# Will this change to a Trainium2 kernel pass its check?

The kernel runs 3 model parts in a row (w2v, aftf, olmo1) on the 8 cores of one Trainium2 chip. It is written with Tile and Bass and kept as a source tree under src/, which a build step joins into one file. The check builds it, runs it in the instruction-level simulator with the race detector on, and compares the outputs with a reference. The source before the change passes.

## The change

~~~diff
--- a/src/aftf/plan.py
+++ b/src/aftf/plan.py
@@ -6,8 +6,8 @@
     "wq2": (22 * KB, (128, 8, 128), BF16, 6, 10),
     "wk2": (24 * KB, (128, 8, 128), BF16, 6, 10),
     "wv2": (20 * KB, (128, 8, 128), BF16, 6, 10),
-    "wup2": (26 * KB, (128, 8, 512), BF16, 3, 14),
-    "wdn2": (34 * KB, (128, 4, 1024), BF16, 6, 14),
+    "wup2": (26 * KB, (128, 8, 512), BF16, 12, 14),
+    "wdn2": (34 * KB, (128, 4, 1024), BF16, 12, 14),
     "wo2": (165 * KB, (128, 8, 1024), BF16, 9, 12),
     "x1_s": (123 * KB + 512, (128, 8, 64), BF16, 8, 10),
     "x1_d": (135 * KB, (128, 8, 512), BF16, 7, 10),
--- a/src/common/project.py
+++ b/src/common/project.py
@@ -39,7 +39,7 @@
     with section(K, "bias_" + p.x) as s:
         s.pool.tick(K.nc.gpsimd.tensor_tensor(out=x[:, :], in0=x[:, :], in1=after[0 : p.T, :], op=ALU.add))
         s.last(s.pool, x, after)
-def columns(K, p):
+def columns(K, p, loads=()):
     nc, a, T = K.nc, K.A, p.T
     z, h, vec = a[p.z], a[p.h], a[p.vec]
     with section(K, "columns_" + p.h) as s:
@@ -48,7 +48,10 @@
             for i, k in enumerate(chunks):
                 x = z[p.at : p.at + T, :].rearrange("p (f k) -> p f k", k=8)[:, :, k]
                 step = nc.tensor.transpose(ps[:, T * i : T * i + T], x, a["ident"][p.at : p.at + T, p.at : p.at + T])
-            clock.wait(s.pe.tick(step))
+            full = s.pe.tick(step)
+            clock.wait(full)
+            if half:
+                K.stream.put(K, s, loads, full)
             for i, k in enumerate(chunks):
                 g, b = vec[:, p.gain + k : p.gain + k + 1], vec[:, p.bias + k : p.bias + k + 1]
                 out, in_ = h[:, k, :], ps[:, T * i : T * i + T]
--- a/src/olmo1/fold.py
+++ b/src/olmo1/fold.py
@@ -1,38 +1,19 @@
 from src.common.section import section
 from src.common.types import ALU
-class Fold:
-    def __init__(self, K, c):
-        self.K, self.c, self.i, self.scaled, self.added = K, c, 0, [], []
-        self.todo = [(w, k) for w in ("up", "gate") for k in range(8)]
-    def into(self, s):
-        self.s = s
-    def step(self):
-        if self.i < len(self.todo):
-            self.scaled.append(self.scale(*self.todo[self.i]))
-        if 0 < self.i <= len(self.todo):
-            self.add(*self.todo[self.i - 1])
-        self.i += 1
-    def scale(self, w, k):
-        s, a, nc = self.s, self.K.A, self.K.nc
-        high, g, t = a[f"{w}{self.c}1"], a["vec3"], a[f"ft{self.c}{self.i % 3}"]
-        s.last(s.dve, high, g, t)
-        s.dve.wait(*self.added[-2:-1])
-        return s.dve.tick(nc.vector.tensor_scalar(out=t[:, :], in0=high[:, k, :], scalar1=g[:, 8 + k : 9 + k], scalar2=None, op0=ALU.mult))
-    def add(self, w, k):
-        s, a, nc = self.s, self.K.A, self.K.nc
-        low, g, t = a[f"{w}{self.c}0"], a["vec3"], a[f"ft{self.c}{(self.i - 1) % 3}"]
-        s.dve.wait(self.scaled[self.i - 1])
-        s.last(s.dve, low, g, t)
-        w_, gain = low[:, k, :], g[:, k : k + 1]
-        step = nc.vector.scalar_tensor_tensor(out=w_, in0=w_, scalar=gain, in1=t[:, :], op0=ALU.mult, op1=ALU.add)
-        self.added.append(s.dve.tick(step))
-def steps(K, fold, n=None):
-    left = len(fold.todo) + 1 - fold.i
-    n = left if n is None else min(n, left)
-    if not n:
-        return
-    with section(K, f"fold{fold.c}{fold.i}") as s:
-        fold.into(s)
-        for _ in range(n):
-            fold.step()
+def run(K, w, half):
+    nc, a, added = K.nc, K.A, []
+    low, high, g = a[f"{w}_l{half}"], a[f"{w}_h{half}"], a["vec3"]
+    def scale(i):
+        k, t = 4 * half + i, a[f"ft{i % 2}"]
+        s.dve.wait(*added[i - 2 : i - 1] if i > 1 else ())
+        return s.dve.tick(nc.vector.tensor_scalar(out=t[:, :], in0=high[:, i, :], scalar1=g[:, 8 + k : 9 + k], scalar2=None, op0=ALU.mult))
+    with section(K, f"fold_{w}{half}") as s:
+        scaled = scale(0)
+        for i in range(4):
+            then = scale(i + 1) if i < 3 else None
+            s.dve.wait(scaled)
+            x, gain = low[:, i, :], g[:, 4 * half + i : 4 * half + i + 1]
+            added.append(s.dve.tick(nc.vector.scalar_tensor_tensor(out=x, in0=x, scalar=gain, in1=a[f"ft{i % 2}"][:, :], op0=ALU.mult, op1=ALU.add)))
+            scaled = then
+        s.last(s.dve, low, high, g, a["ft0"], a["ft1"])
 
--- a/src/olmo1/gateup.py
+++ b/src/olmo1/gateup.py
@@ -9,8 +9,8 @@
             ps, sg = a.pair[j], a[f"sg{j}"]
             for i, w in enumerate(("gate", "up")):
                 for c in range(8):
-                    piece = a[f"{w}{half}0"]
-                    lhsT = piece[:, c, :].rearrange("p (m j) -> p m j", j=4)[:, :, 2 * (q % 2) + j]
+                    piece = a[f"{w}_l{c // 4}"]
+                    lhsT = piece[:, c % 4, 512 * half : 512 * half + 512].rearrange("p (m j) -> p m j", j=4)[:, :, 2 * (q % 2) + j]
                     s.last(s.pe, piece)
                     step = nc.tensor.matmul(ps[:, i, 0:256], lhsT=lhsT, rhs=z[:, :, 32 * c : 32 * c + 32], start=c == 0, stop=c == 7)
                 full = s.pe.tick(step)
--- a/src/olmo1/load.py
+++ b/src/olmo1/load.py
@@ -6,9 +6,10 @@
 def gate_up(K, *names):
     loads = []
     for n in names:
-        c, h, src = int(n[-2]), int(n[-1]), K.ins["olmo1_w_" + n[:-2]]
-        rows = src[1024 * h : 1024 * h + 1024, 512 * c : 512 * c + 512]
-        loads.append((K.A[n], K.A[n][:, :, :], rows.rearrange("(p k) n -> p k n", k=8)))
+        w, h, k = n[:-3], "lh".index(n[-2]), 4 * int(n[-1])
+        rows = K.ins["olmo1_w_" + w][1024 * h : 1024 * h + 1024, :].rearrange("(p k) n -> p k n", k=8)
+        for c in range(k, k + 4, 2):
+            loads.append((K.A[n], K.A[n][:, c - k : c - k + 2, :], rows[:, c : c + 2, :]))
     return loads
 def down(K, *names):
     loads = []
--- a/src/olmo1/plan.py
+++ b/src/olmo1/plan.py
@@ -1,13 +1,11 @@
 from src.common.types import BF16, F32
 KB = 1024
-AT = {"gate00": 0, "gate01": 8, "up00": 46, "up01": 54, "gate10": 16, "gate11": 86, "up10": 8, "up11": 54}
-SPAN = {"gate00": (3, 15), "up00": (3, 15), "gate01": (3, 6), "up01": (3, 6), "gate10": (13, 16), "up10": (8, 16), "gate11": (13, 16), "up11": (8, 16)}
+AT = {"gate_l0": (0, 3, 16), "gate_l1": (8, 4, 16), "up_l0": (46, 3, 16), "up_l1": (54, 3, 16), "up_h0": (26, 3, 6), "up_h1": (34, 6, 6), "gate_h0": (26, 9, 11), "gate_h1": (86, 13, 15)}
 DOWN = {"dn00": (70, 13), "dn01": (78, 13), "dn10": (165, 16), "dn11": (26, 16)}
 PLAN = {
-    **{n: (o * KB, (128, 8, 512), BF16, *SPAN[n]) for n, o in AT.items()},
+    **{n: (o * KB, (128, 4, 1024), BF16, since, until) for n, (o, since, until) in AT.items()},
     **{n: (o * KB, (128, 2, 2048), BF16, since, 17) for n, (o, since) in DOWN.items()},
-    **{f"ft0{i}": ((16 + i) * KB, (128, 512), BF16, 6, 12) for i in range(3)},
-    **{f"ft1{i}": ((102 + i) * KB, (128, 512), BF16, 9, 16) for i in range(3)},
+    **{f"ft{i}": ((16 + 2 * i) * KB, (128, 1024), BF16, 6, 15) for i in range(2)},
     "z3_s": (67 * KB, (128, 8, 32), BF16, 15, 16),
     "z3_d": (135 * KB, (128, 8, 256), BF16, 11, 16),
     **{f"hid3_s{q}": ((62 + q) * KB, (128, 2, 256), BF16, 16, 17) for q in range(4)},
--- a/src/schedule.py
+++ b/src/schedule.py
@@ -38,7 +38,7 @@
         rest = qkv.Rest(K, load.project(K) + load.kept(K) + load.up(K) + load.down(K) + load.after(K) + olmo1_load.vectors(K))
         attend.steps(K, both, 12, rest, head=lambda s: w2v_enter.tiles(K, s))
         scatter(K, "mixA_d", "mixA_s")
-        attend.steps(K, both, 3, rest, kept=attend.FLIPS, loads={0: aftf_load.up(K) + olmo1_load.gate_up(K, "up00", "up01")})
+        attend.steps(K, both, 3, rest, kept=attend.FLIPS, loads={0: olmo1_load.gate_up(K, "up_l0", "up_h0", "up_l1", "gate_l0")})
         project.matmuls(K, A)
         project.statistics(K, A)
         aftf_load.columns(K)
@@ -49,8 +49,9 @@
         project.bias(K, A)
         tables.load(K, ACTF.Gelu_apprx_tanh)
         olmo1_load.cast(K)
-        mlp.run(K, A, range(4), range(4), dve=False, loads=olmo1_load.gate_up(K, "gate00", "gate01") + aftf_load.early(K) + aftf_load.positions(K) + aftf_load.after(K))
-        olmo1_fold.steps(K, olmo1_fold.Fold(K, 0))
+        mlp.run(K, A, range(4), range(4), dve=False, loads=olmo1_load.gate_up(K, "up_h1", "gate_l1") + aftf_load.early(K) + aftf_load.positions(K) + aftf_load.after(K))
+        olmo1_fold.run(K, "up", 0)
+        olmo1_fold.run(K, "up", 1)
         scatter(K, "pA_d0", "pA_s0")
         mlp.run(K, A, downs=range(4, 8), dve=False)
         pA = scatter(K, "pA_d1", "pA_s1", later=True)
@@ -72,11 +73,12 @@
         x1()
         gather(K, "hB_d", "hB_s")
         project.bias(K, B)
-        mix.run(K, aftf_load.late(K)[1:])
+        mix.run(K)
         scatter(K, "mix2_d", "mix2_s")
         tables.load(K, ACTF.Gelu_apprx_tanh)
-        mlp.run(K, B, (0, 1))
-        project.matmuls(K, P, aftf_load.down(K) + olmo1_load.gate_up(K, "up11"))
+        olmo1_fold.run(K, "gate", 0)
+        mlp.run(K, B, (0, 1), loads=aftf_load.late(K)[1:])
+        project.matmuls(K, P, aftf_load.up(K) + aftf_load.down(K))
         project.statistics(K, P)
         project.norm(K, P)
         mlp.run(K, B, (2,))
@@ -87,12 +89,13 @@
         mlp.run(K, B, (3,), (0, 1), dve=False)
     with exchange.round_of(K, 7, "p2_0_d0", "p2_0_d1", "z3_d", "pB_d0", "pB_d1", "y0_root", "y1_root0"):
         stores.send_stripes(K, a["y0_root"], w2v.A.stripes, a["yA"])
-        mlp.run(K, C, range(4), range(4), loads=olmo1_load.gate_up(K, "gate10"))
+        mlp.run(K, C, range(4), range(4), loads=olmo1_load.gate_up(K, "gate_h1"))
         scatter(K, "p2_0_d0", "p2_0_s0")
         mlp.run(K, C, downs=range(4, 8))
         scatter(K, "p2_0_d1", "p2_0_s1")
-        mlp.run(K, B, downs=(2, 3, 4))
-        finish.run(K, C, ("stg2", 2), olmo1_load.gate_up(K, "up10", "gate11"))
+        olmo1_fold.run(K, "gate", 1)
+        mlp.run(K, B, downs=(2, 3, 4), dve=False)
+        finish.run(K, C, ("stg2", 2), olmo1_load.down(K, "dn00"))
         olmo1_enter.run(K, a["y2"])
         mlp.run(K, B, downs=(5, 6))
         olmo1_enter.columns(K)
@@ -100,16 +103,12 @@
         mlp.run(K, B, downs=(7,))
         mlp.run(K, D, range(4))
         tables.load(K, ACTF.Silu)
-        fold = olmo1_fold.Fold(K, 1)
-        olmo1_fold.steps(K, fold, 9)
         z3()
         scatter(K, "pB_d0", "pB_s0")
         scatter(K, "pB_d1", "pB_s1")
         stores.send_rows(K, a["y1_root0"], a["y2"][0:32, :])
-        gateup.quarter(K, 0, olmo1_load.down(K, "dn00", "dn01", "dn10", "dn11"))
-        olmo1_fold.steps(K, fold, 4)
+        gateup.quarter(K, 0, olmo1_load.down(K, "dn01", "dn10", "dn11"))
         gateup.quarter(K, 1)
-        olmo1_fold.steps(K, fold)
         finish.run(K, B)
     names = ("p2_1_d0", "p2_1_d1", "p3_d0", "p3_d1", "y0_root", "y1_root1", "y2_root0", "y2_root1")
     with exchange.round_of(K, 8, *names):
~~~

## Review

The diff sets the first of the two numbers of wup2 and wdn2 to 12, re-cuts the gate and up tiles, and adds K.stream.put in columns with a new parameter loads. What order of phases, loads and folds does src/schedule.py hold before the change?

~~~text
$ cat -n src/schedule.py | sed -n '1,80p'
1	from src.aftf import enter, mix, near
2	from src.aftf import groups as aftf_groups
3	from src.aftf import load as aftf_load
4	from src.aftf import plan as aftf_plan
5	from src.common import arena, consts, exchange, finish, mlp, project, stores, tables
6	from src.common.context import Kernel
7	from src.common.types import ACTF
8	from src.olmo1 import down, gateup
9	from src.olmo1 import enter as olmo1_enter
10	from src.olmo1 import fold as olmo1_fold
11	from src.olmo1 import load as olmo1_load
12	from src.olmo1 import plan as olmo1_plan
13	from src.w2v import attend, load, qkv
14	from src.w2v import enter as w2v_enter
15	from src.w2v import config as w2v
16	from src.w2v import plan as w2v_plan
17	from src.w2v.groups import GROUP
18	PLAN = {**consts.PLAN, **w2v_plan.PLAN, **aftf_plan.PLAN, **olmo1_plan.PLAN}
19	def run(tc, ins, outs):
20	    nc = tc.nc
21	    with nc.sbuf_tensor("arena", [128, arena.SIZE // 4], arena.F32) as slab:
22	        K = Kernel(tc, ins, outs, arena.Arena(nc, slab, PLAN))
23	        with tc.manual_schedule():
24	            stages(K)
25	def stages(K):
26	    a, load_ = K.A, K.stream.issue
27	    A, B, (C, D), P = GROUP["A"], GROUP["B"], aftf_groups.STRIPES, aftf_groups.PROJECT
28	    load_(K, "first", load.first(K))
29	    load.entered(K)
30	    consts.make(K)
31	    qkv.zeros(K)
32	    load_(K, "late_rows", load.late_rows(K) + aftf_load.rows(K))
33	    K.read_rank()
34	    with exchange.round_of(K, 5, "h0_1", "mixA_d", "hA_d", "pA_d0", "pA_d1"):
35	        w2v_enter.rows_first(K)
36	        gather(K, "h0_1", "h0_s")
37	        both = attend.Attend(K, (w2v.A, w2v.B))
38	        rest = qkv.Rest(K, load.project(K) + load.kept(K) + load.up(K) + load.down(K) + load.after(K) + olmo1_load.vectors(K))
39	        attend.steps(K, both, 12, rest, head=lambda s: w2v_enter.tiles(K, s))
40	        scatter(K, "mixA_d", "mixA_s")
41	        attend.steps(K, both, 3, rest, kept=attend.FLIPS, loads={0: aftf_load.up(K) + olmo1_load.gate_up(K, "up00", "up01")})
42	        project.matmuls(K, A)
43	        project.statistics(K, A)
44	        aftf_load.columns(K)
45	        project.norm(K, A)
46	        project.columns(K, A)
47	        gather(K, "hA_d", "hA_s")
48	        attend.steps(K, both, 5, rest)
49	        project.bias(K, A)
50	        tables.load(K, ACTF.Gelu_apprx_tanh)
51	        olmo1_load.cast(K)
52	        mlp.run(K, A, range(4), range(4), dve=False, loads=olmo1_load.gate_up(K, "gate00", "gate01") + aftf_load.early(K) + aftf_load.positions(K) + aftf_load.after(K))
53	        olmo1_fold.steps(K, olmo1_fold.Fold(K, 0))
54	        scatter(K, "pA_d0", "pA_s0")
55	        mlp.run(K, A, downs=range(4, 8), dve=False)
56	        pA = scatter(K, "pA_d1", "pA_s1", later=True)
57	        attend.steps(K, both, 6, rest)
58	        pA()
59	    with exchange.round_of(K, 6, "mixB_d", "x1_d", "hB_d", "mix2_d", "h2_d0", "h2_d1"):
60	        scatter(K, "mixB_d", "mixB_s")
61	        finish.run(K, A, ("stg2", 0), aftf_load.late(K)[:1])
62	        enter.run(K, a["yA"])
63	        project.columns(K, aftf_groups.ENTER)
64	        x1 = gather(K, "x1_d", "x1_s", later=True)
65	        enter.residual(K, a["yA"])
66	        project.matmuls(K, B)
67	        near.weigh(K)
68	        project.statistics(K, B)
69	        near.flip(K)
70	        project.norm(K, B)
71	        project.columns(K, B)
72	        x1()
73	        gather(K, "hB_d", "hB_s")
74	        project.bias(K, B)
75	        mix.run(K, aftf_load.late(K)[1:])
76	        scatter(K, "mix2_d", "mix2_s")
77	        tables.load(K, ACTF.Gelu_apprx_tanh)
78	        mlp.run(K, B, (0, 1))
79	        project.matmuls(K, P, aftf_load.down(K) + olmo1_load.gate_up(K, "up11"))
80	        project.statistics(K, P)
~~~

What stands in the rest of src/schedule.py, from the eighty-first line on, around rounds 7 and 8?

~~~text
$ cat -n src/schedule.py | sed -n '81,150p'
81	        project.norm(K, P)
82	        mlp.run(K, B, (2,))
83	        for p in (C, D):
84	            project.columns(K, p)
85	            gather(K, p.hd, p.h)
86	        project.bias(K, P)
87	        mlp.run(K, B, (3,), (0, 1), dve=False)
88	    with exchange.round_of(K, 7, "p2_0_d0", "p2_0_d1", "z3_d", "pB_d0", "pB_d1", "y0_root", "y1_root0"):
89	        stores.send_stripes(K, a["y0_root"], w2v.A.stripes, a["yA"])
90	        mlp.run(K, C, range(4), range(4), loads=olmo1_load.gate_up(K, "gate10"))
91	        scatter(K, "p2_0_d0", "p2_0_s0")
92	        mlp.run(K, C, downs=range(4, 8))
93	        scatter(K, "p2_0_d1", "p2_0_s1")
94	        mlp.run(K, B, downs=(2, 3, 4))
95	        finish.run(K, C, ("stg2", 2), olmo1_load.gate_up(K, "up10", "gate11"))
96	        olmo1_enter.run(K, a["y2"])
97	        mlp.run(K, B, downs=(5, 6))
98	        olmo1_enter.columns(K)
99	        z3 = gather(K, "z3_d", "z3_s", later=True)
100	        mlp.run(K, B, downs=(7,))
101	        mlp.run(K, D, range(4))
102	        tables.load(K, ACTF.Silu)
103	        fold = olmo1_fold.Fold(K, 1)
104	        olmo1_fold.steps(K, fold, 9)
105	        z3()
106	        scatter(K, "pB_d0", "pB_s0")
107	        scatter(K, "pB_d1", "pB_s1")
108	        stores.send_rows(K, a["y1_root0"], a["y2"][0:32, :])
109	        gateup.quarter(K, 0, olmo1_load.down(K, "dn00", "dn01", "dn10", "dn11"))
110	        olmo1_fold.steps(K, fold, 4)
111	        gateup.quarter(K, 1)
112	        olmo1_fold.steps(K, fold)
113	        finish.run(K, B)
114	    names = ("p2_1_d0", "p2_1_d1", "p3_d0", "p3_d1", "y0_root", "y1_root1", "y2_root0", "y2_root1")
115	    with exchange.round_of(K, 8, *names):
116	        stores.send_stripes(K, a["y0_root"], w2v.B.stripes, a["yB"])
117	        gateup.quarter(K, 2)
118	        gateup.quarter(K, 3)
119	        down.residual(K)
120	        stores.store(K, *stores.stripe_moves(K, a["y0_root"], w2v.A.stripes), (K.outs[1][0:256, :], a["y1_root0"][:, :]))
121	        mlp.run(K, D, downs=range(8))
122	        scatter(K, "p2_1_d0", "p2_1_s0")
123	        scatter(K, "p2_1_d1", "p2_1_s1")
124	        stores.store(K, *stores.stripe_moves(K, a["y0_root"], w2v.B.stripes))
125	        for c in range(4):
126	            down.part(K, c)
127	            if c > 1:
128	                scatter(K, f"p3_d{c - 2}", f"p3_s{c - 2}")
129	            if c == 2:
130	                finish.run(K, D)
131	                stores.send_rows(K, a["y1_root1"], a["y2"][32:64, :])
132	        down.total(K, 0)
133	        stores.send_rows(K, a["y2_root0"], a["y3_0"][:, :])
134	        down.total(K, 1)
135	        stores.send_rows(K, a["y2_root1"], a["y3_1"][:, :])
136	        stores.store(K, (K.outs[1][256:512, :], a["y1_root1"][:, :]))
137	    stores.store(K, (K.outs[2][:, 0:1536], a["y2_root0"][:, :]))
138	    stores.store(K, (K.outs[2][:, 1536:2048], a["y2_root1"][:, :]))
139	def gather(K, dst, src, later=False):
140	    return exchange.gather(K, K.A[dst][:, :, :], K.A[src][:, :, :], later)
141	def scatter(K, dst, src, later=False):
142	    return exchange.scatter(K, K.A[dst][:, :, :], K.A[src][:, :, :], later)
~~~

Lines 1 to 142 of src/schedule.py show the calls of project.columns, which get no loads in the diff either, and the gate and up loads of rounds 5, 6 and 7. What is half in columns, where does the diff put its stream call, and how do matmuls pass on their loads?

~~~text
$ cat -n src/common/project.py | sed -n '1,70p'
1	from src.common import norms
2	from src.common.section import section
3	from src.common.types import ACTF, ALU
4	def matmuls(K, p, loads=()):
5	    nc, a, T = K.nc, K.A, p.T
6	    mix, w = a[p.mix], a[p.w]
7	    with section(K, "project_" + p.x) as s:
8	        for half, bank in enumerate(p.halves):
9	            ps, cols = a.bank(bank)[0:T, :], slice(512 * half, 512 * half + 512)
10	            if p.bias_row:
11	                nc.tensor.matmul(ps, lhsT=a["ones"][0:1, 0:T], rhs=a[p.bias_row][0:1, cols], start=True, stop=False)
12	                s.last(s.pe, a["ones"], a[p.bias_row])
13	            for r in range(8):
14	                mm = nc.tensor.matmul(ps, lhsT=mix[:, r, :], rhs=w[:, r, cols], start=r == 0 and not p.bias_row, stop=r == 7)
15	                if half == r == 0:
16	                    K.stream.put(K, s, loads, s.pe.tick(mm))
17	            s.free(s.pe.tick(mm), a.pair[bank // 2])
18	        s.last(s.pe, mix, w)
19	def statistics(K, p):
20	    nc, a, T = K.nc, K.A, p.T
21	    x, xb, sc = a[p.x], a[p.xb], a[p.scratch][0:T, p.row, :]
22	    with section(K, "stats_" + p.x) as s:
23	        for half, bank in enumerate(p.halves):
24	            ps, cols = a.bank(bank), slice(512 * half, 512 * half + 512)
25	            s.dve.wait(s.dve.tick(nc.vector.tensor_tensor(out=x[:, cols], in0=xb[:, cols], in1=ps[0:T, :], op=ALU.add)))
26	            s.last(s.dve, a.pair[bank // 2])
27	            ready = s.dve.tick(nc.vector.bn_stats(out=sc[:, 2 + 6 * half : 8 + 6 * half], in_=x[:, cols]))
28	        norms.rstd(s, nc, sc, p.eps, a["power"][0:T, 0:1], norms.mean_var(s, nc, sc, ready))
29	        s.last(s.dve, x, xb)
30	        s.last(s.pool, a["power"], a[p.scratch])
31	def norm(K, p):
32	    nc, a, T = K.nc, K.A, p.T
33	    x, z, sc = a[p.x], a[p.z], a[p.scratch][0:T, p.row, :]
34	    with section(K, "norm_" + p.x) as s:
35	        s.dve.tick(norms.normalize(nc, z[0:T, :], x[:, :], sc))
36	        s.last(s.dve, x, z, a[p.scratch])
37	def bias(K, p):
38	    x, after = K.A[p.x], K.A[p.after]
39	    with section(K, "bias_" + p.x) as s:
40	        s.pool.tick(K.nc.gpsimd.tensor_tensor(out=x[:, :], in0=x[:, :], in1=after[0 : p.T, :], op=ALU.add))
41	        s.last(s.pool, x, after)
42	def columns(K, p):
43	    nc, a, T = K.nc, K.A, p.T
44	    z, h, vec = a[p.z], a[p.h], a[p.vec]
45	    with section(K, "columns_" + p.h) as s:
46	        for half, clock in enumerate((s.dve, s.act)):
47	            ps, chunks = a.half(p.banks[half]), (range(5), range(5, 8))[half]
48	            for i, k in enumerate(chunks):
49	                x = z[p.at : p.at + T, :].rearrange("p (f k) -> p f k", k=8)[:, :, k]
50	                step = nc.tensor.transpose(ps[:, T * i : T * i + T], x, a["ident"][p.at : p.at + T, p.at : p.at + T])
51	            clock.wait(s.pe.tick(step))
52	            for i, k in enumerate(chunks):
53	                g, b = vec[:, p.gain + k : p.gain + k + 1], vec[:, p.bias + k : p.bias + k + 1]
54	                out, in_ = h[:, k, :], ps[:, T * i : T * i + T]
55	                if half:
56	                    step = nc.scalar.activation(out=out, in_=in_, func=ACTF.Identity, bias=b, scale=g)
57	                else:
58	                    step = nc.vector.tensor_scalar(out=out, in0=in_, scalar1=g, scalar2=b, op0=ALU.mult, op1=ALU.add)
59	            clock.tick(step)
60	            s.last(clock, h, vec, a.pair[p.banks[half] // 2])
61	        s.last(s.pe, z, a["ident"])
~~~

The loads of the diff reach the DMA queues through K.stream. Which lines over the whole of src/ define or call the stream, its put and issue, and the arena?

~~~text
$ grep -rnE 'stream|class |arena|def put|def issue|def last' src
src/olmo1/gateup.py:18:                    K.stream.put(K, s, loads, full)
src/olmo1/fold.py:3:class Fold:
src/schedule.py:5:from src.common import arena, consts, exchange, finish, mlp, project, stores, tables
src/schedule.py:21:    with nc.sbuf_tensor("arena", [128, arena.SIZE // 4], arena.F32) as slab:
src/schedule.py:22:        K = Kernel(tc, ins, outs, arena.Arena(nc, slab, PLAN))
src/schedule.py:26:    a, load_ = K.A, K.stream.issue
src/common/section.py:5:class Clock:
src/common/section.py:17:class Section:
src/common/section.py:25:    def last(self, clock, *tensors):
src/common/arena.py:16:class Arena:
src/common/stream.py:3:class Stream:
src/common/stream.py:7:    def put(self, K, s, loads, *marks):
src/common/stream.py:18:    def issue(self, K, name, loads):
src/common/mlp.py:6:class Banks:
src/common/mlp.py:56:                    K.stream.put(K, s, loads, (s.pe, 1))
src/common/project.py:16:                    K.stream.put(K, s, loads, s.pe.tick(mm))
src/common/finish.py:23:            K.stream.put(K, s, loads if h else (), full)
src/common/context.py:4:from src.common.stream import Stream
src/common/context.py:6:class Kernel:
src/common/context.py:12:    stream: Any = None
src/common/context.py:16:        self.stream = Stream(self.tc)
src/aftf/mix.py:34:        K.stream.put(K, s, loads, full)
src/aftf/load.py:4:from src.common.stream import blocked, folded
src/build.py:3:The modules import each other as usual, by full path: "from src.common.arena import place", "from src.common import arena".
src/build.py:43:class Module:
src/build.py:112:            self.edit(n.lineno, line.index(n.name.encode(), line.index(b"class " if isinstance(n, ast.ClassDef) else b"def ", n.col_offset) + 4), n.name, self.prefix + n.name)
src/w2v/config.py:7:class Group:
src/w2v/attend.py:16:class Attend:
src/w2v/attend.py:125:                K.stream.put(K, s, loads[i], (s.pe, s.pe.n))
src/w2v/load.py:3:from src.common.stream import blocked, folded
src/w2v/qkv.py:40:class Rest:
src/w2v/qkv.py:78:        K.stream.put(K, self.s, self.loads, self.full)
~~~

project.columns numbers its two halves 0 and 1, and the diff puts the loads inside half 1, after its transposes. Schedule passes none. src/common/stream.py is 20-odd lines: what does put make each load wait for, and which queues carry them?

~~~text
$ cat -n src/common/stream.py | sed -n '1,60p'
1	from src.common.section import section, whole
2	RING = 8
3	class Stream:
4	    def __init__(self, tc):
5	        self.ring = [tc.alloc_semaphore(f"load{i}") for i in range(RING)]
6	        self.turn = 0
7	    def put(self, K, s, loads, *marks):
8	        s.sp.wait(*marks)
9	        for tensor, dst, src, *slow in loads:
10	            sem = self.ring[self.turn % RING]
11	            n = s.loads.get(sem.num, 0)
12	            if self.turn >= RING:
13	                K.nc.sync.wait_ge(sem, n)
14	            s.loads[sem.num] = n + 16
15	            K.nc.sync.dma_start(out=dst, in_=src, allow_slow_non_contiguous=bool(slow)).then_inc(sem, 16)
16	            s.done.setdefault((sem, n + 16), []).append(whole(tensor))
17	            self.turn += 1
18	    def issue(self, K, name, loads):
19	        with section(K, "load_" + name) as s:
20	            self.put(K, s, loads)
21	def folded(K, name, src, k=8):
22	    t = K.A[name]
23	    return t, whole(t), K.ins[src][:, :].rearrange("(p k) n -> p k n", k=k)
24	def blocked(K, name, src):
25	    t = K.A[name]
26	    return t, whole(t), K.ins[src][:, :].rearrange("(k p) n -> p k n", p=128)
~~~

A plan line gives each tile an offset, a shape, a type and two numbers. What do the since and until numbers in a PLAN line mean in src/common/arena.py, and how does one tile wait for the tile under it?

~~~text
$ cat -n src/common/arena.py | sed -n '1,75p'
1	from src.common.types import BF16, F32
2	SIZE = 207 * 1024
3	PAIRS = 4
4	ROOT = {"y0_root": [1280, 1024], "y1_root0": [256, 1024], "y1_root1": [256, 1024], "y2_root0": [256, 1536], "y2_root1": [256, 512]}
5	def width(shape, dtype):
6	    n = 4 if dtype == F32 else 2
7	    for d in shape[1:]:
8	        n *= d
9	    return n
10	def check(plan):
11	    rows = [(o, o + width(s, t), a, b, n) for n, (o, s, t, a, b) in plan.items()]
12	    for i, (lo, hi, a, b, n) in enumerate(rows):
13	        assert hi <= SIZE and lo % 32 == 0, f"{n} ends at {hi}"
14	        for lo2, hi2, a2, b2, n2 in rows[:i]:
15	            assert hi <= lo2 or hi2 <= lo or b < a2 or b2 < a, f"{n} and {n2} share bytes in stages {max(a, a2)}..{min(b, b2)}"
16	class Arena:
17	    def __init__(self, nc, slab, plan):
18	        check(plan)
19	        base = nc.lookup_mloc(slab).addr
20	        self.t = {n: nc.alloc_sbuf_tensor_at(n, list(s), t, offset=base + o) for n, (o, s, t, _, _) in plan.items()}
21	        for name, shape in ROOT.items():
22	            self.t[name] = nc.dram_tensor(name, shape, BF16)
23	        self.pair = [nc.alloc_psum_tensor(f"pair{i}", [128, 2, 512], F32) for i in range(PAIRS)]
24	    def __getitem__(self, name):
25	        return self.t[name]
26	    def bank(self, i):
27	        return self.pair[i // 2][:, i % 2, :]
28	    def half(self, i):
29	        return self.pair[i // 2][:, i % 2, :].bitcast(BF16)
~~~

Which tiles of src/ share bytes with up_h0, up_h1, gate_h0, gate_h1, ft0, ft1, wup2 and wdn2?

~~~text
$ grep -rnE 'KB|SPAN|PLAN|^AT|^DOWN' src
src/olmo1/plan.py:2:KB = 1024
src/olmo1/plan.py:3:AT = {"gate00": 0, "gate01": 8, "up00": 46, "up01": 54, "gate10": 16, "gate11": 86, "up10": 8, "up11": 54}
src/olmo1/plan.py:4:SPAN = {"gate00": (3, 15), "up00": (3, 15), "gate01": (3, 6), "up01": (3, 6), "gate10": (13, 16), "up10": (8, 16), "gate11": (13, 16), "up11": (8, 16)}
src/olmo1/plan.py:5:DOWN = {"dn00": (70, 13), "dn01": (78, 13), "dn10": (165, 16), "dn11": (26, 16)}
src/olmo1/plan.py:6:PLAN = {
src/olmo1/plan.py:7:    **{n: (o * KB, (128, 8, 512), BF16, *SPAN[n]) for n, o in AT.items()},
src/olmo1/plan.py:8:    **{n: (o * KB, (128, 2, 2048), BF16, since, 17) for n, (o, since) in DOWN.items()},
src/olmo1/plan.py:9:    **{f"ft0{i}": ((16 + i) * KB, (128, 512), BF16, 6, 12) for i in range(3)},
src/olmo1/plan.py:10:    **{f"ft1{i}": ((102 + i) * KB, (128, 512), BF16, 9, 16) for i in range(3)},
src/olmo1/plan.py:11:    "z3_s": (67 * KB, (128, 8, 32), BF16, 15, 16),
src/olmo1/plan.py:12:    "z3_d": (135 * KB, (128, 8, 256), BF16, 11, 16),
src/olmo1/plan.py:13:    **{f"hid3_s{q}": ((62 + q) * KB, (128, 2, 256), BF16, 16, 17) for q in range(4)},
src/olmo1/plan.py:14:    "sg0": (193 * KB, (128, 256), F32, 16, 16),
src/olmo1/plan.py:15:    "sg1": (194 * KB, (128, 256), F32, 16, 16),
src/olmo1/plan.py:16:    "y1T": (66 * KB, (128, 256), BF16, 15, 17),
src/olmo1/plan.py:17:    "p3_s0": (102 * KB, (128, 8, 384), BF16, 17, 17),
src/olmo1/plan.py:18:    "p3_s1": (114 * KB, (128, 8, 128), BF16, 17, 17),
src/olmo1/plan.py:19:    "p3_d0": (127 * KB, (128, 8, 384), BF16, 16, 17),
src/olmo1/plan.py:20:    "p3_d1": (133 * KB, (128, 8, 128), BF16, 16, 17),
src/olmo1/plan.py:21:    "y3T0": (67 * KB, (128, 384), BF16, 17, 17),
src/olmo1/plan.py:22:    "y3T1": (66 * KB + 512, (128, 128), BF16, 17, 17),
src/olmo1/plan.py:23:    "y3_0": (121 * KB, (32, 1536), BF16, 17, 17),
src/olmo1/plan.py:24:    "y3_1": (124 * KB, (32, 512), BF16, 17, 17),
src/olmo1/plan.py:25:    "vec3": (197 * KB + 320, (128, 16), F32, 0, 15),
src/olmo1/plan.py:26:    "vec3_b": (197 * KB + 384, (128, 16), BF16, 0, 5),
src/schedule.py:18:PLAN = {**consts.PLAN, **w2v_plan.PLAN, **aftf_plan.PLAN, **olmo1_plan.PLAN}
src/schedule.py:22:        K = Kernel(tc, ins, outs, arena.Arena(nc, slab, PLAN))
src/common/consts.py:2:KB = 1024
src/common/consts.py:3:PLAN = {
src/common/consts.py:4:    "ident": (203 * KB, (128, 128), BF16, 0, 17),
src/common/consts.py:5:    "power": (203 * KB + 256, (128, 8), F32, 0, 17),
src/common/consts.py:6:    "warm": (203 * KB + 288, (128, 8), F32, 0, 17),
src/common/consts.py:7:    "ones": (204 * KB, (1, 512), BF16, 0, 17),
src/common/consts.py:8:    "ident_f": (64 * KB + 512, (128, 128), F32, 0, 0),
src/aftf/plan.py:2:KB = 1024
src/aftf/plan.py:3:PLAN = {
src/aftf/plan.py:4:    "pos": (42 * KB, (128, 4, 512), BF16, 6, 9),
src/aftf/plan.py:5:    "nearT": (156 * KB + 256, (128, 1280), BF16, 8, 10),
src/aftf/plan.py:6:    "wq2": (22 * KB, (128, 8, 128), BF16, 6, 10),
src/aftf/plan.py:7:    "wk2": (24 * KB, (128, 8, 128), BF16, 6, 10),
(123 lines in all)
~~~

The grep listed the new neighbours in part: pos at 42 KB, wq2, wk2. No load of gate_h0 stands in the diff. What does src/common/section.py do with last and done?

~~~text
$ cat -n src/common/section.py | sed -n '1,80p'
1	from contextlib import contextmanager
2	ENGINES = ("tensor", "scalar", "vector", "gpsimd")
3	def whole(t):
4	    return t[tuple(slice(None) for _ in t.shape)]
5	class Clock:
6	    def __init__(self, section, engine, sem):
7	        self.section, self.engine, self.sem, self.n, self.seen = section, engine, sem, 0, {}
8	    def tick(self, step):
9	        step.then_inc(self.sem, 1)
10	        self.n += 1
11	        return self, self.n
12	    def wait(self, *marks):
13	        for clock, n in marks:
14	            if clock.section is self.section and self.seen.get(clock, 0) < n:
15	                self.seen[clock] = n
16	                self.engine.wait_ge(clock.sem, n)
17	class Section:
18	    def __init__(self, nc, sems, done):
19	        self.done, self.at_end, self.loads = done, {}, {}
20	        self.sp = Clock(self, nc.sync, None)
21	        self.clocks = [Clock(self, getattr(nc, e), sem) for e, sem in zip(ENGINES, sems)]
22	        self.pe, self.act, self.dve, self.pool = self.clocks
23	    def free(self, mark, *tensors):
24	        self.done.setdefault((mark[0].sem, mark[1]), []).extend(map(whole, tensors))
25	    def last(self, clock, *tensors):
26	        for t in tensors:
27	            self.at_end[clock, t.name] = t
28	    def close(self):
29	        for (clock, _), t in self.at_end.items():
30	            self.free((clock, clock.n), t)
31	        for c in self.clocks:
32	            if c.n:
33	                self.done.setdefault((c.sem, c.n), [])
34	@contextmanager
35	def section(K, name):
36	    done = {}
37	    with K.nc.named_scope(name), K.tc.tile_critical(name=name, done=done):
38	        s = Section(K.nc, K.sems, done)
39	        yield s
40	        s.close()
~~~

The grep for the plans came back with 123 lines cut to 40. Which lines of src/ use gate_up, the names of the gate and up tiles, wup2 or wdn2, so that a load of gate_h0 or a reader left with an old name shows?

~~~text
$ grep -rnE 'gate_up|gate[_0-9{]|up[01_{]|"gate|"up|wup2|wdn2|columns\(|\{w\}|ft[01{]' src
src/olmo1/gateup.py:7:    with section(K, f"gateup{q}") as s:
src/olmo1/gateup.py:10:            for i, w in enumerate(("gate", "up")):
src/olmo1/gateup.py:12:                    piece = a[f"{w}{half}0"]
src/olmo1/plan.py:3:AT = {"gate00": 0, "gate01": 8, "up00": 46, "up01": 54, "gate10": 16, "gate11": 86, "up10": 8, "up11": 54}
src/olmo1/plan.py:4:SPAN = {"gate00": (3, 15), "up00": (3, 15), "gate01": (3, 6), "up01": (3, 6), "gate10": (13, 16), "up10": (8, 16), "gate11": (13, 16), "up11": (8, 16)}
src/olmo1/plan.py:9:    **{f"ft0{i}": ((16 + i) * KB, (128, 512), BF16, 6, 12) for i in range(3)},
src/olmo1/plan.py:10:    **{f"ft1{i}": ((102 + i) * KB, (128, 512), BF16, 9, 16) for i in range(3)},
src/olmo1/fold.py:6:        self.todo = [(w, k) for w in ("up", "gate") for k in range(8)]
src/olmo1/fold.py:17:        high, g, t = a[f"{w}{self.c}1"], a["vec3"], a[f"ft{self.c}{self.i % 3}"]
src/olmo1/fold.py:23:        low, g, t = a[f"{w}{self.c}0"], a["vec3"], a[f"ft{self.c}{(self.i - 1) % 3}"]
src/olmo1/enter.py:13:def columns(K):
src/olmo1/load.py:6:def gate_up(K, *names):
src/schedule.py:41:        attend.steps(K, both, 3, rest, kept=attend.FLIPS, loads={0: aftf_load.up(K) + olmo1_load.gate_up(K, "up00", "up01")})
src/schedule.py:44:        aftf_load.columns(K)
src/schedule.py:46:        project.columns(K, A)
src/schedule.py:52:        mlp.run(K, A, range(4), range(4), dve=False, loads=olmo1_load.gate_up(K, "gate00", "gate01") + aftf_load.early(K) + aftf_load.positions(K) + aftf_load.after(K))
src/schedule.py:63:        project.columns(K, aftf_groups.ENTER)
src/schedule.py:71:        project.columns(K, B)
src/schedule.py:79:        project.matmuls(K, P, aftf_load.down(K) + olmo1_load.gate_up(K, "up11"))
src/schedule.py:84:            project.columns(K, p)
src/schedule.py:90:        mlp.run(K, C, range(4), range(4), loads=olmo1_load.gate_up(K, "gate10"))
src/schedule.py:95:        finish.run(K, C, ("stg2", 2), olmo1_load.gate_up(K, "up10", "gate11"))
src/schedule.py:98:        olmo1_enter.columns(K)
src/common/arena.py:19:        base = nc.lookup_mloc(slab).addr
src/common/project.py:42:def columns(K, p):
src/aftf/mix.py:25:        out, near = K.A.bank(bank)[:, 128 * r : 512], K.A["nearT"][:, columns(r)]
src/aftf/mix.py:26:        step = nc.tensor.matmul(out, lhsT=src[:, r, :], rhs=near, start=r == 0, stop=r == 3, skip_group_check=True)
src/aftf/groups.py:7:        T=32, at=32 * h, z="zg2", h=f"h2_s{h}", vec="vec2", gain=GM, bias=BM, banks=((4, 5), (0, 2))[h], hd=f"h2_d{h}", wup="wup2", hid=f"hid2_{h}", bup=BUP,
src/aftf/groups.py:8:        wdn="wdn2", ps=f"p2_{h}_s", pd=f"p2_{h}_d", x="xC", y="y2",
src/aftf/near.py:3:def columns(r):
src/aftf/near.py:29:            emptied.append(s.act.tick(nc.scalar.copy(nearT[:, columns(r)], ps[:, 128 * r : 512])))
src/aftf/plan.py:9:    "wup2": (26 * KB, (128, 8, 512), BF16, 3, 14),
src/aftf/plan.py:10:    "wdn2": (34 * KB, (128, 4, 1024), BF16, 6, 14),
src/aftf/load.py:9:def columns(K):
src/aftf/load.py:25:    return [folded(K, "wup2", "aftf_w_mup")]
src/aftf/load.py:27:    return [blocked(K, "wdn2", "aftf_w_mdown")]
src/w2v/groups.py:8:        after="bd1", banks=banks, hd=f"h{n}_d", wup="wup1", hid="hid" + n, bup=BUP, wdn="wdn1", ps=f"p{n}_s", pd=f"p{n}_d", y="y" + n, at=0,
src/w2v/plan.py:25:    "wup1": (86 * KB, (128, 8, 512), BF16, 0, 9),
src/w2v/enter.py:40:        sent = row_columns(K, s, x)
src/w2v/enter.py:106:def row_columns(K, s, ready):
(41 lines in all)
~~~

Gate and up tiles now lie at 0 to 16, 26 to 42, 46 to 62 and 86 to 94 KB, with ft0 and ft1 at 16 to 20 KB. Which tiles does the w2v plan put there, with what stages, leaving out the tiles already printed from src/olmo1/plan.py?

~~~text
$ grep -rnE '\(?\(?[^0-9]([0-9]|1[0-9]|2[0-9]|3[0-9]|4[0-9]|5[0-9]|6[01]|8[0-9]|9[0-3]|7[0-9]) \* KB|range\([0-9]+\)\},|\+ [0-9a-z]\) \* KB' src/w2v/plan.py
4:    **{f"xt{t}": ((46 + 2 * t) * KB, (128, 1024), BF16, 0, 0) for t in range(5)},
5:    "xe1": (56 * KB, (80, 1024), BF16, 0, 0),
7:    "h0_s": (58 * KB, (128, 8, 80), BF16, 0, 1),
9:    "h0_1": (10 * KB, (128, 8, 640), BF16, 0, 2),
23:    **{f"pT{i}": ((181 * KB, 147 * KB + 512)[i // 2] + 4480 * (i % 2), (128, 5, 448), BF16, 2, 6) for i in range(4)},
24:    "wo1": (70 * KB, (128, 8, 1024), BF16, 0, 7),
25:    "wup1": (86 * KB, (128, 8, 512), BF16, 0, 9),
41:    **{f"pA_s{h}": (165 * KB + 4096 * h, (128, 8, 256), BF16, 6, 8) for h in range(2)},
42:    **{f"pA_d{h}": (173 * KB + 4096 * h, (128, 8, 256), BF16, 0, 8) for h in range(2)},
43:    **{f"pB_s{h}": (181 * KB + 6144 * h, (128, 8, 384), BF16, 11, 13) for h in range(2)},
44:    **{f"pB_d{h}": (143 * KB + 6144 * h, (128, 8, 384), BF16, 11, 13) for h in range(2)},
47:    "rows0": (22 * KB, (1, 2304), BF16, 0, 0),
48:    "rows1": (27 * KB, (1, 2688), BF16, 0, 1),
~~~

The listing shows gate_up called at lines 41, 52, 79, 90 and 95 of src/schedule.py; the diff rewrites those calls and none names gate_h0, while it folds gate half 0 before mlp B. How do the libraries judge a read of bytes never written by that tensor?

~~~text
$ grep -rnE '[Uu]ninitiali[sz]ed|[Uu]nwritten|never written|stale|not (been )?(written|initiali[sz]ed)|overwritten by' lib/concourse
(library or docs, not printed)
~~~

Whether gate_h0 at 26 KB finds bytes of up_h0 or of a later tile decides what the fold reads, and wup2 follows there. Which tiles does src/aftf/plan.py place from 26 to 42 KB, in which stages?

~~~text
$ cat -n src/aftf/plan.py | sed -n '1,50p'
1	from src.common.types import BF16, F32
2	KB = 1024
3	PLAN = {
4	    "pos": (42 * KB, (128, 4, 512), BF16, 6, 9),
5	    "nearT": (156 * KB + 256, (128, 1280), BF16, 8, 10),
6	    "wq2": (22 * KB, (128, 8, 128), BF16, 6, 10),
7	    "wk2": (24 * KB, (128, 8, 128), BF16, 6, 10),
8	    "wv2": (20 * KB, (128, 8, 128), BF16, 6, 10),
9	    "wup2": (26 * KB, (128, 8, 512), BF16, 3, 14),
10	    "wdn2": (34 * KB, (128, 4, 1024), BF16, 6, 14),
11	    "wo2": (165 * KB, (128, 8, 1024), BF16, 9, 12),
12	    "x1_s": (123 * KB + 512, (128, 8, 64), BF16, 8, 10),
13	    "x1_d": (135 * KB, (128, 8, 512), BF16, 7, 10),
14	    "heT": (62 * KB, (128, 512), BF16, 10, 10),
15	    "hvT": (63 * KB, (128, 512), BF16, 10, 10),
16	    "sig": (64 * KB, (128, 512), BF16, 10, 10),
17	    "heN": (65 * KB, (128, 4, 128), BF16, 10, 10),
18	    "hvN": (66 * KB, (128, 4, 128), BF16, 10, 10),
19	    "rden": (114 * KB, (128, 512), F32, 10, 10),
20	    "mix2_s": (119 * KB, (128, 8, 64), BF16, 10, 12),
21	    "mix2_d": (120 * KB, (128, 8, 64), BF16, 10, 12),
22	    "xC": (110 * KB, (64, 1024), F32, 8, 15),
23	    "zg2": (205 * KB, (64, 1024), BF16, 8, 15),
24	    **{f"h2_s{h}": (124 * KB + 512 + 512 * h, (128, 8, 32), BF16, 12, 14) for h in range(2)},
25	    **{f"h2_d{h}": ((127 + 4 * h) * KB, (128, 8, 256), BF16, 10, 14) for h in range(2)},
26	    **{f"hid2_{h}": ((155 + 2 * h) * KB, (128, 4, 256), BF16, 14, 14) for h in range(2)},
27	    **{f"p2_{h}_s{j}": ((165 + 8 * h + 2 * j) * KB, (128, 8, 128), BF16, 14, 15) for h in range(2) for j in range(2)},
28	    **{f"p2_{h}_d{j}": ((169 + 8 * h + 2 * j) * KB, (128, 8, 128), BF16, 13, 15) for h in range(2) for j in range(2)},
29	    "y2": (42 * KB, (64, 1024), BF16, 15, 17),
30	    "bo2": (199 * KB, (64, 1024), BF16, 5, 8),
31	    "bd2": (201 * KB, (64, 1024), BF16, 5, 15),
32	    "vec2": (197 * KB + 160, (128, 40), F32, 0, 15),
33	    "rows2": (34 * KB, (1, 4992), BF16, 0, 5),
34	    "stg2": (197 * KB + 512, (128, 3, 16), F32, 4, 15),
35	    "negmax": (198 * KB + 512, (128, 8), F32, 0, 10),
36	    "bkrow": (198 * KB + 128, (1, 128), BF16, 0, 10),
37	}
~~~

Lines of src/aftf/plan.py show no third tile on 26 to 34 KB between up_h0, gate_h0 and wup2; the library grep gave names of a check for uninitialized reads, in lib/concourse/timeline_sim.py lines 176 and 287, but not its rule. gate_h0 has no load in the diff or the printed schedule. Does the check stop at the fold of gate half 0?

## Verdict

1. The change cuts gate and up into row halves, folds gate 0 in round 6 before mlp B (0,1), and gives project.columns a loads parameter.
2. Before, schedule.py lines 41, 52, 79, 90 and 95 loaded each of the eight gate and up tiles that AT names.
3. Now the gate_up calls name up_l0, up_h0, up_l1, gate_l0, up_h1, gate_l1 and gate_h1. None names gate_h0, and the calls of project.columns at lines 46, 63, 71 and 84 stay without loads.
4. fold.run("gate", 0) reads a["gate_h0"], 26 to 34 KB, stages 9 to 11. The bytes there were last written for up_h0, loaded for stages 3 to 6. This weighs most: a read of a tensor that nothing wrote.
5. Shared bytes: up_h0 ends at 6, gate_h0 runs 9 to 11, wup2 begins at 12; up_h1 ends at 6, wdn2 begins at 12; rows2 at 34 KB ends at 5. check in src/common/arena.py, lines 10 to 15, asserts the rest; the plans were not read in full, so this stays open, likely harmless.
6. put with empty loads only adds a wait on a PE tick already made in that section (project.py 51, stream.py 8).
7. Open: how the section's done marks order the wup2 load after the fold, the moved loads of mix, finish and mlp, ft reuse and dve=False; tile_critical was not read. How the simulator reports step 4 was not read; likely a bad read rather than wrong values.

Forecast: bad read.

## The check

~~~text
tile_stack_w2v_aftf_olmo1.py: 39 modules, 1448 lines
E   concourse.bass_interp.WorkerFailure: Worker process crashed during simulation: 1 (exit code 1), 2 (exit code 1), 3 (exit code 1), 4 (exit code 1), 5 (exit code 1), 6 (exit code 1), 7 (exit code 1), 8 (exit code 1)
E   Worker 1 raised RuntimeError: Attempt to read data for sbuf tensor timed_kernel/gate_h0_211 (id: 124) accessed memory that's potentially conflicting with
E     - timed_kernel/up_h0_209 (debug: Some(OpDebugInfo(OpDebugInfoData { op_name: None, tensorizer_id: None, filename: Some("tile_stack_w2v_aftf_olmo1.py"), lineno: Some(423), bass_funcname: Some("common_arena__Arena.__init__"), kernel_name: Some("test_tile_stack_w2v_aftf_olmo1:timed_kernel"), 
E    [len(self.mem_ids) = 150]
E   caused by RuntimeError: in instruction I-1936: OpDebugInfo(OpDebugInfoData { op_name: None, tensorizer_id: None, filename: Some("tile_stack_w2v_aftf_olmo1.py"), lineno: Some(783), bass_funcname: Some("olmo1_fold__run.<locals>.scale"), kernel_name: Some("test_tile_stack_w2v_aftf_olmo1:timed_kernel/fold_gate0"), 
E   (The other workers' errors are in this exception's `raised`, and on stderr.)
1 failed
~~~

## Finding the cause

The check stopped as asked: worker 1 raised in scale of fold_gate0, reading gate_h0 against bytes last written as up_h0. Which lines of the changed src/ call gate_up or hand loads to project.columns, and which mention gate_h0?

~~~text
$ grep -rnE 'gate_up\(|columns\(|gate_h0|olmo1_fold' src
src/olmo1/plan.py:3:AT = {"gate_l0": (0, 3, 16), "gate_l1": (8, 4, 16), "up_l0": (46, 3, 16), "up_l1": (54, 3, 16), "up_h0": (26, 3, 6), "up_h1": (34, 6, 6), "gate_h0": (26, 9, 11), "gate_h1": (86, 13, 15)}
src/olmo1/enter.py:13:def columns(K):
src/olmo1/load.py:6:def gate_up(K, *names):
src/schedule.py:10:from src.olmo1 import fold as olmo1_fold
src/schedule.py:41:        attend.steps(K, both, 3, rest, kept=attend.FLIPS, loads={0: olmo1_load.gate_up(K, "up_l0", "up_h0", "up_l1", "gate_l0")})
src/schedule.py:44:        aftf_load.columns(K)
src/schedule.py:46:        project.columns(K, A)
src/schedule.py:52:        mlp.run(K, A, range(4), range(4), dve=False, loads=olmo1_load.gate_up(K, "up_h1", "gate_l1") + aftf_load.early(K) + aftf_load.positions(K) + aftf_load.after(K))
src/schedule.py:53:        olmo1_fold.run(K, "up", 0)
src/schedule.py:54:        olmo1_fold.run(K, "up", 1)
src/schedule.py:64:        project.columns(K, aftf_groups.ENTER)
src/schedule.py:72:        project.columns(K, B)
src/schedule.py:79:        olmo1_fold.run(K, "gate", 0)
src/schedule.py:86:            project.columns(K, p)
src/schedule.py:92:        mlp.run(K, C, range(4), range(4), loads=olmo1_load.gate_up(K, "gate_h1"))
src/schedule.py:96:        olmo1_fold.run(K, "gate", 1)
src/schedule.py:101:        olmo1_enter.columns(K)
src/common/project.py:42:def columns(K, p, loads=()):
src/aftf/mix.py:25:        out, near = K.A.bank(bank)[:, 128 * r : 512], K.A["nearT"][:, columns(r)]
src/aftf/near.py:3:def columns(r):
src/aftf/near.py:29:            emptied.append(s.act.tick(nc.scalar.copy(nearT[:, columns(r)], ps[:, 128 * r : 512])))
src/aftf/load.py:9:def columns(K):
src/w2v/enter.py:40:        sent = row_columns(K, s, x)
src/w2v/enter.py:106:def row_columns(K, s, ready):
~~~

The repair would hand a load to a section whose mark is a tick of the tensor engine. Where does tile_critical in lib/concourse/tile.py define what done does for a DMA's semaphore and for tensors, so that the overwrite of up_h0 waits?

~~~text
$ grep -rnE 'def tile_critical|done\b.*(sem|tensor|AP)|kept semaphore' lib/concourse/tile.py
(library or docs, not printed)
~~~

The greps answered that gate_h0 stands in the plan but in no load, and that no columns call passes loads; the done question stays unanswered, since the library lines shown did not define tile_critical. Does loading gate_h0 in columns of group B cure the read, with the order to the fold left to the sections' tensors?

Each worker message that was printed names gate_h0 (id 124) read in scale of src/olmo1/fold.py, section fold_gate0, while its bytes belong to up_h0. src/olmo1/plan.py line 3 puts both at 26 KB, up_h0 in stages 3 to 6 and gate_h0 in 9 to 11. The gate_up calls at lines 41, 52 and 92 of src/schedule.py name seven of the eight tiles; gate_h0 is not in them, and the only line of the grep over src/ that holds the name is its entry in src/olmo1/plan.py. The up_h0 load of line 41 is therefore the last write of those bytes when line 79 folds gate half 0. The change set it off: it gave columns in src/common/project.py a loads parameter, yet line 72 hands project.columns(K, B) no load.

~~~diff
--- a/src/schedule.py
+++ b/src/schedule.py
@@ -69,7 +69,7 @@
         project.statistics(K, B)
         near.flip(K)
         project.norm(K, B)
-        project.columns(K, B)
+        project.columns(K, B, olmo1_load.gate_up(K, "gate_h0"))
         x1()
         gather(K, "hB_d", "hB_s")
         project.bias(K, B)
~~~

The two DMAs of gate_h0 then start in columns of group B, behind the up folds and ahead of the fold of gate half 0 and of the wup2 load. The read error of gate_h0 should go, and the check likely passes, as the other tiles keep their loads.

~~~text
tile_stack_w2v_aftf_olmo1.py: 39 modules, 1448 lines
Relative error of output 0 in the simulator: 3.680e-03
Relative error of output 1 in the simulator: 4.888e-03
Relative error of output 2 in the simulator: 5.939e-03
1 passed
~~~

## Why

The changed src/olmo1/plan.py puts up_h0 and gate_h0 at 26 KB, in stages 3 to 6 and 9 to 11, and line 79 of src/schedule.py folds gate half 0. No gate_up call of the change names gate_h0. The check stopped in scale of fold_gate0: the read through gate_h0 met memory potentially conflicting with up_h0. With one edit, a load of gate_h0 handed to project.columns(K, B) at line 72, the check passed, which bears out the missing load; no run shows whether another place would do.

In these runs the fold of gate_h0 failed with no load of that tile and held with one issued ahead of it; in the source before the change, too, each high half had its load ahead of its fold.

Read before the verdict: src/schedule.py:1-80, src/schedule.py:81-150, src/common/project.py:1-70, src/common/stream.py:1-60, src/common/arena.py:1-75, src/common/section.py:1-80, src/aftf/plan.py:1-50.
